# Will this change to a Trainium2 kernel pass its check?

The kernel runs 3 model parts in a row (switch, bloom560, glmedge) on the 8 cores of one Trainium2 chip. It is written with Tile and Bass and kept as a source tree under src/, which a build step joins into one file. The check builds it, runs it in the instruction-level simulator with the race detector on, and compares the outputs with a reference. The source before the change passes.

## The change

~~~diff
--- a/src/bloom560/mlp.py
+++ b/src/bloom560/mlp.py
@@ -9,12 +9,12 @@
         bank = a.bank(3 + g % 4)
         if g >= 4:
             act.wait(nc.tensor, ticks[g - 4])
-        for m in range(4 * g, 4 * g + 4):
-            for t in range(KT):
-                if g == 0:
-                    ready[t][0].wait(nc.tensor, ready[t][1])
-                w = getattr(a, f"wu2_{t}")
-                last = nc.tensor.matmul(bank[:, 128 * (m % 4) : 128 * (m % 4) + 128], w[:, 512 * g + m % 4 : 512 * g + 512 : 4], a.h3t[:, t, :], start=t == 0, stop=t == KT - 1)
+        steps = [(m, t) for m in range(4) for t in range(KT)]
+        for m, t in steps if g else sorted(steps, key=lambda x: x[1]):
+            if g == 0:
+                ready[t][0].wait(nc.tensor, ready[t][1])
+            w = getattr(a, f"wu2_{t}")
+            last = nc.tensor.matmul(bank[:, 128 * m : 128 * m + 128], w[:, 512 * g + m : 512 * g + 512 : 4], a.h3t[:, t, :], start=t == 0, stop=t == KT - 1, skip_group_check=g == 0)
         pe.wait(s, pe(last))
         for m in range(4 * g, 4 * g + 4):
             last = s.activation(a.hid2[:, m, :], bank[:, 128 * (m % 4) : 128 * (m % 4) + 128], ACTF.Gelu_apprx_tanh, bias=turned(a, "bloom560_b_up", 8 * (m % 4) + g))
--- a/src/bloom560/sections.py
+++ b/src/bloom560/sections.py
@@ -17,6 +17,7 @@
     ):
         touch(k, pe="comb", act="z2t", dve="y0b z2")
         k.act.wait(k.nc.scalar, k.act(k.nc.scalar.activation(k.a.y0b[:, 767:768], k.a.zeros[:, 0:1], ACTF.Copy)))
+        warm(k, 4, 8)
         front.norm(k, *combine.combine(k))
         finished(k, k.dve, "z2t")
 def attend(k):
@@ -29,6 +30,7 @@
     ):
         glm_front.constants(k)
         touch(k, pe="wqkv2", act="qa2 vt2 v2 p2", dve="k2 qb2 s2 mix2")
+        warm(k, 3, 3)
         biases = prepare.biases(k)
         warm(k, 3, 14)
         rest(k, "z2t")
--- a/src/switch/sections.py
+++ b/src/switch/sections.py
@@ -41,6 +41,7 @@
             if i % 2:
                 x.turn(i // 2)
         gain = columns.copy_sixes(k, a.bank(1), sixes)
+        warm(k, 3, 5)
         got_b = load.load_bias(k)
         load.load_out_projection(k)
         load.load_own_tokens(k)
@@ -95,7 +96,7 @@
         route.sender(k)
         outproj.begin(k)
         touch(k, pe="wo1", act="sent", dve="h1", bank=6, spare=5)
-        warm(k, 6, 2)
+        warm(k, 6, 6)
         outproj.select(k, outproj.project(k))
         finished(k, k.act, "sent")
         finished(k, k.dve, "sent")
~~~

## Review

The change reorders the first group of matmuls in src/bloom560/mlp.py and adds warm calls. Which lines of src define or call warm, and with which arguments?

~~~text
$ grep -rnE '\bwarm\(|def warm' src
src/bloom560/sections.py:33:        warm(k, 3, 14)
src/bloom560/sections.py:53:        warm(k, 2, 4)
src/bloom560/sections.py:72:        warm(k, 3, 10)
src/bloom560/front.py:7:    warm(k, 4, 8)
src/bloom560/outproj.py:25:    warm(k, 3, 8)
src/switch/sections.py:23:        warm(k, 3, 12)
src/switch/sections.py:98:        warm(k, 6, 2)
src/switch/sections.py:104:        warm(k, 6, 6)
src/switch/sections.py:118:        warm(k, 6, 2)
src/switch/route.py:12:    warm(k, 6, 1)
src/switch/route.py:23:    warm(k, 6, 3)
src/switch/outproj.py:31:    warm(k, 6, 6)
src/common/warm.py:2:def warm(k, bank, n):
src/common/softmax.py:134:        warm(self.k, 1, 1)
src/common/softmax.py:142:        warm(self.k, 1, 5)
src/glmedge/sections.py:14:        warm(k, 3, 5)
src/glmedge/sections.py:17:        warm(k, 3, 3)
src/glmedge/sections.py:22:        warm(k, 3, 2)
~~~

The grep listed 18 lines; warm is defined at src/common/warm.py line 2 and takes k, bank and n. What does warm write and read, and does it wait on or signal any semaphore?

~~~text
$ cat -n src/common/warm.py | sed -n '1,60p'
1	from src.common.kernel import ACTF
2	def warm(k, bank, n):
3	    out = k.a.bank(bank) if isinstance(bank, int) else bank
4	    for _ in range(n):
5	        k.nc.tensor.matmul(out, k.a.zeros[:, 0:128], k.a.zeros[:], start=True, stop=True)
6	def touch(k, pe="", act="", dve="", bank=7, spare=6):
7	    nc, column = k.nc, k.a.first_column
8	    for name in pe.split():
9	        nc.tensor.matmul(k.a.bank(bank)[0:1, 0:1], column(name), k.a.zeros[:, 0:1], start=True, stop=True)
10	    for names, eng, c, row in ((act, nc.scalar, k.act, 0), (dve, nc.vector, k.dve, 32)):
11	        cells = [column(name) for name in names.split()] + [k.a.bank(spare)[row : row + 1, 0:1]]
12	        for cell in cells:
13	            rows = slice(0, 128) if cell.shape[0] == 128 else slice(row, row + 1)
14	            last = eng.activation(cell, k.a.zeros[rows, 0:1], ACTF.Copy) if eng is nc.scalar else eng.memset(cell, 0.0)
15	        c.wait(eng, c(last))
16	    return k.dve.n
~~~

Warm at lines 2 to 5 issues n matmuls that overwrite the named bank with products of zeros, with neither wait nor signal. So each added warm may overwrite a bank still being read. How does src/bloom560/mlp.py fill its banks, and who reads them?

~~~text
$ cat -n src/bloom560/mlp.py | sed -n '1,60p'
1	from src.bloom560.config import FT, KT
2	from src.bloom560.outproj import HALVES, row_bias
3	from src.common.columns import turned
4	from src.common.kernel import ACTF
5	def up(k, ready):
6	    nc, a, pe, act, s = k.nc, k.a, k.pe, k.act, k.nc.scalar
7	    ticks = []
8	    for g in range(FT // 4):
9	        bank = a.bank(3 + g % 4)
10	        if g >= 4:
11	            act.wait(nc.tensor, ticks[g - 4])
12	        for m in range(4 * g, 4 * g + 4):
13	            for t in range(KT):
14	                if g == 0:
15	                    ready[t][0].wait(nc.tensor, ready[t][1])
16	                w = getattr(a, f"wu2_{t}")
17	                last = nc.tensor.matmul(bank[:, 128 * (m % 4) : 128 * (m % 4) + 128], w[:, 512 * g + m % 4 : 512 * g + 512 : 4], a.h3t[:, t, :], start=t == 0, stop=t == KT - 1)
18	        pe.wait(s, pe(last))
19	        for m in range(4 * g, 4 * g + 4):
20	            last = s.activation(a.hid2[:, m, :], bank[:, 128 * (m % 4) : 128 * (m % 4) + 128], ACTF.Gelu_apprx_tanh, bias=turned(a, "bloom560_b_up", 8 * (m % 4) + g))
21	        ticks.append(act(last))
22	    return ticks
23	def down(k, ticks, late):
24	    nc, a = k.nc, k.a
25	    done = []
26	    for lo, hi in HALVES:
27	        row_bias(k, 1, lo)
28	        for m in range(FT):
29	            k.act.wait(nc.tensor, ticks[m // 4])
30	            if lo == 0 and m % 4 == 0 and m // 4 in late:
31	                nc.tensor.wait_ge(*late[m // 4])
32	            w = getattr(a, f"wd2_{m // 4}")
33	            last = nc.tensor.matmul(a.ps[:, lo:hi], a.hid2[:, m, :], w[:, m % 4, lo:hi], start=False, stop=m == FT - 1, skip_group_check=True)
34	        done.append(k.pe(last))
35	    return done
~~~

Two of the added warm calls lie in src/bloom560/sections.py. What stands before and after each added warm there, and before mlp.up?

~~~text
$ cat -n src/bloom560/sections.py | sed -n '1,80p'
1	from src.bloom560 import attention, front, load, mlp, outproj, prepare
2	from src.common.kernel import ACTF
3	from src.common.norm import LN_EXP
4	from src.common.order import finished, section
5	from src.common.stream import rest
6	from src.common.warm import touch, warm
7	from src.glmedge import front as glm_front
8	from src.glmedge import load as glm_load
9	from src.glmedge import mlp as glm_mlp
10	from src.switch import combine
11	def begin(k):
12	    with section(
13	        k, "bloom_norm",
14	        pe="ps comb back_in ident z2 zeros",
15	        act="ps zeros y0b mv2 z2t",
16	        dve="ps y0b st2 mv2 z2",
17	    ):
18	        touch(k, pe="comb", act="z2t", dve="y0b z2")
19	        k.act.wait(k.nc.scalar, k.act(k.nc.scalar.activation(k.a.y0b[:, 767:768], k.a.zeros[:, 0:1], ACTF.Copy)))
20	        front.norm(k, *combine.combine(k))
21	        finished(k, k.dve, "z2t")
22	def attend(k):
23	    with section(
24	        k, "bloom_attention",
25	        pe="ps ident vrows vquads wraw2 ba2 wext2 bx2 wqkv2 zall2_0 zall2_1 vt2 qa2 qb2 k2 p2 pt2 v2 nat2 zeros",
26	        act="ps zeros bias2 qa2 vt2 v2 s2 negm2 p2 pt2 mix2",
27	        dve="ps cols bias2 qa2 qb2 k2 v2 alibi2 negm2 s2 pt2 rec2 nat2 mix2",
28	        pool="strip3",
29	    ):
30	        glm_front.constants(k)
31	        touch(k, pe="wqkv2", act="qa2 vt2 v2 p2", dve="k2 qb2 s2 mix2")
32	        biases = prepare.biases(k)
33	        warm(k, 3, 14)
34	        rest(k, "z2t")
35	        load.load_up(k, (6,))
36	        k.dve.wait(k.nc.sync, biases)
37	        load.load_up(k, (2, 7))
38	        load.load_row_biases(k)
39	        load.load_down(k, range(4))
40	        attention.attention(k, biases)
41	def feed(k):
42	    nc = k.nc
43	    with section(
44	        k, "bloom_mlp",
45	        pe="ps zeros ones brow2 ident y0b got2 wo2 z3 h3t hid2 y1b " + " ".join(f"wd2_{i}" for i in range(8)),
46	        act="ps zeros mv2 shift2 z3 h3t hid2 cols r3 gate3",
47	        dve="w3u colv",
48	    ):
49	        touch(k, pe="wo2 wu2_0 wu2_3 wu2_6 wu2_2 wu2_7 wd2_0 wd2_1", act="hid2", dve="z3 h3t")
50	        rest(k, "mix2")
51	        late = load.load_down(k, range(4, 8))
52	        outproj.begin(k)
53	        warm(k, 2, 4)
54	        ticks = outproj.project(k)
55	        k.pe.wait(nc.sync, ticks[-1])
56	        loaded = glm_load.load_gate_up(k)
57	        ready = outproj.norm(k, ticks)
58	        glm_front.own_rows(k)
59	        finished(k, k.dve, "own3")
60	        gelu = mlp.up(k, ready)
61	        finished(k, k.pe, *(f"wu2_{i}" for i in range(8)))
62	        k.pe.wait(nc.sync, k.pe.n)
63	        glm_load.load_down(k)
64	        nc.scalar.preload_act_table_set(LN_EXP)
65	        fold = glm_mlp.Fold(k, loaded)
66	        fold.multiply("gate")
67	        finished(k, k.act, "w3g")
68	        fold.multiply("up")
69	        finished(k, k.act, "w3u")
70	        fold.add("gate", range(8))
71	        done = mlp.down(k, gelu, late)
72	        warm(k, 3, 10)
73	        glm_front.scale(k, glm_front.round_rows(k, done, lambda: fold.add("up", range(4))))
74	        finished(k, k.dve, *"ps st2 mv2 shift2 z3 h3t junk3 r3 strip3 w3g z4".split())
75	        fold.add("up", range(4, 8))
~~~

Lines 12 to 17 of mlp.py run each column group to its stop before the next start; the change opens four groups in one bank. What do the docs say about the span of start's zeroing?

~~~text
$ grep -rnE 'skip_group_check|zero.region|pending.zero|zero_region|accumulation group|2 ?KB|2KiB' docs
(library or docs, not printed)
~~~

The docs grep pointed to memories/02-psum.md lines 105 to 169 and 226, among others. How do those lines treat interleaved starts, and does the simulator follow them?

~~~text
$ cat -n docs/trainium-docs/memories/02-psum.md | sed -n '105,172p'
(library or docs, not printed)
~~~

The 02-psum.md lines say a start clears the accumulate bits of the whole bank on its quadrants, so earlier open groups lose partial sums silently under the skipped check, and the simulator copies this. That is the first hazard. Others may be overwrites of banks by the added warms. In src/switch/sections.py, what surrounds the warm added near line 43?

~~~text
$ cat -n src/switch/sections.py | sed -n '1,80p'
1	from itertools import chain
2	from src.bloom560 import load as bloom_load
3	from src.bloom560 import prepare
4	from src.common import columns, constants
5	from src.common.norm import LN_EXP
6	from src.common.order import finished, section
7	from src.common.stream import landed, rest, resume
8	from src.common.warm import touch, warm
9	from src.switch import attention, experts, front, load, outproj, qkv, route
10	def attend(k):
11	    nc, a = k.nc, k.a
12	    with section(
13	        k, "switch_attention",
14	        pe="ps ident zeros six x1all h1t w_raw qa1 qb1 k1 p1 pt1 v1 nat1 flip",
15	        act="ps x1all junk_s r1 colv h1t qf1 k1 v1 s1 negm1 p1 pt1 mix1",
16	        dve="ps counti row16 colv x1all junk_v r1 h1t side k1 qf1 qa1 qb1 bias_a bias_b s1 negm1 pt1 rec1 nat1 mix1",
17	        pool=constants.ALL + " w_raw six wext2 v1 mix1",
18	    ):
19	        got_s = columns.load_sixes(k)
20	        nc.scalar.preload_act_table_set(LN_EXP)
21	        first = constants.begin(k)
22	        k.pool.wait(nc.tensor, first)
23	        warm(k, 3, 12)
24	        got_i = k.load_index()
25	        got_x = front.load_x(k, 0, 2) | front.load_x(k, 2, 2)
26	        got_w = qkv.load_w(k, qkv.K)
27	        got_x |= front.load_x(k, 4, 4)
28	        got_w |= qkv.load_w(k, qkv.Q, qkv.V)
29	        k.pid, k.pid_sp = k.find(nc.vector, got_i), k.find(nc.sync, got_i)
30	        k.half, k.half_s, k.half_sp = k.pid % 2, k.find(nc.scalar, got_i) % 2, k.pid_sp % 2
31	        got_w = qkv.own_first(k, got_w, k.find(nc.gpsimd, got_i) % 2)
32	        x = front.Tokens(k, got_x)
33	        for i in range(4):
34	            x.square(i)
35	            if i % 2:
36	                x.rstd(i // 2)
37	        nc.tensor.wait_ge(*got_s)
38	        sixes = columns.turn_sixes(k, a.bank(1))
39	        for i in range(4):
40	            x.scale(i)
41	            if i % 2:
42	                x.turn(i // 2)
43	        gain = columns.copy_sixes(k, a.bank(1), sixes)
44	        got_b = load.load_bias(k)
45	        load.load_out_projection(k)
46	        load.load_own_tokens(k)
47	        route.load_gates(k)
48	        load.load_expert(k, "gate")
49	        columns.load_rest(k)
50	        load.load_expert(k, "up")
51	        for engine in (nc.scalar, nc.vector):
52	            k.dve.wait(engine, gain)
53	        for b in (1, 0, 2):
54	            x.out(0, b)
55	        k.pool.wait(nc.tensor, got_w[qkv.K])
56	        first_k = qkv.project(k, qkv.K, 0, x)
57	        k.pool.wait(nc.tensor, got_w[qkv.Q])
58	        first_q = qkv.project(k, qkv.Q, 0, x)
59	        for i in range(4, 8):
60	            x.square(i)
61	        x.rstd(2)
62	        x.rstd(3)
63	        for i in range(4, 8):
64	            x.scale(i)
65	            if i % 2:
66	                x.turn(i // 2)
67	        k.dve.wait(nc.gpsimd, k.dve.n)
68	        ones = k.pool(nc.gpsimd.memset(a.v1[:, :, :, 64:65], 1.0))
69	        late = constants.build(k)
70	        zeros = k.pool(nc.gpsimd.memset(a.mix1[:], 0.0))
71	        bloom_load.load_qkv(k, prepare.zero(k))
72	        keys = [qkv.keys(k, 0, first_k, on_act=True)]
73	        queries = qkv.queries(k, 0, first_q, on_act=True)
74	        for b in range(3):
75	            x.out(1, b)
76	        second_k = qkv.project(k, qkv.K, 1, x)
77	        k.pool.wait(nc.vector, first)
78	        own = qkv.own(k, 0, queries)
79	        keys.append(qkv.keys(k, 1, second_k, on_act=True))
80	        for ticket in got_b:
~~~

The first part of src/switch/sections.py shows the warm of bank 3 landing between line 43 and the x.out calls at lines 53 and 54, after x.turn of pairs 0 and 1. Which banks do turn and out use?

~~~text
$ cat -n src/switch/front.py | sed -n '1,75p'
1	from src.common.arena import BF
2	from src.common.columns import six
3	from src.common.kernel import ACTF
4	from src.common.norm import mean_square
5	from src.switch.config import D, EPS, KT
6	TURNED = (0, 4, 5)
7	ON_ACT = (1, 3, 4, 5)
8	def load_x(k, first, n):
9	    half, i = first // 4, first % 4
10	    x = k.ins["switch_x"][512 * half : 512 * half + 512, :].rearrange("(p i) f -> p i f", i=4)
11	    return dict.fromkeys(range(first, first + n), k.stream.load(k.a.x1all, k.a.x1all[:, first : first + n, :], x[:, i : i + n, :]))
12	class Tokens:
13	    def __init__(self, k, got):
14	        self.k, self.got, self.ticks, self.squared = k, got, {}, {}
15	    def wait(self, engine, *key):
16	        counter, tick = self.ticks[key]
17	        counter.wait(engine, tick)
18	    def square(self, i):
19	        nc, a = self.k.nc, self.k.a
20	        eng, c, junk = (nc.scalar, self.k.act, a.junk_s) if i in ON_ACT else (nc.vector, self.k.dve, a.junk_v)
21	        eng.wait_ge(*self.got[i])
22	        if eng in self.squared:
23	            c.wait(eng, self.squared[eng])
24	        self.squared[eng] = c(mean_square(nc, eng, junk[:], a.x1all[:, i, :], D, a.r1[:, i : i + 1]))
25	        self.ticks["square", i] = c, self.squared[eng]
26	    def rstd(self, j):
27	        a, s, act = self.k.a, self.k.nc.scalar, self.k.act
28	        r = a.r1[:, 2 * j : 2 * j + 2]
29	        for i in (2 * j, 2 * j + 1):
30	            self.wait(s, "square", i)
31	        act.wait(s, act(s.activation(r, r, ACTF.Ln, bias=EPS)))
32	        self.ticks["rstd", j] = act, act(s.activation(r, r, ACTF.Exp, scale=-0.5))
33	    def scale(self, i):
34	        x, v = self.k.a.x1all[:, i, :], self.k.nc.vector
35	        self.wait(v, "rstd", i // 2)
36	        self.ticks["scale", i] = self.k.dve, self.k.dve(v.tensor_scalar_mul(x, x, self.k.a.r1[:, i : i + 1]))
37	    def turn(self, j):
38	        a, nc, n = self.k.a, self.k.nc, j // 2
39	        for i in (2 * j, 2 * j + 1):
40	            self.wait(nc.tensor, "scale", i)
41	        for c in range(KT):
42	            if j == 2:
43	                self.wait(nc.tensor, "out", 0, c | 1)
44	            for i in (2 * j, 2 * j + 1):
45	                at = 512 * (c % 2) + 128 * (i % 4)
46	                last = nc.tensor.transpose(a.bank(TURNED[c // 2], dtype=BF)[:, at : at + 128], a.x1all[:, i, c::KT], a.ident[:])
47	            if j % 2 and c % 2:
48	                self.ticks["turned", n, c // 2] = self.k.pe, self.k.pe(last)
49	    def out(self, n, b):
50	        a, nc = self.k.a, self.k.nc
51	        eng, counter = (nc.scalar, self.k.act) if b == 1 else (nc.vector, self.k.dve)
52	        self.wait(eng, "turned", n, b)
53	        for c in (2 * b, 2 * b + 1):
54	            out, in_, g = a.h1t[:, c, 512 * n : 512 * n + 512], a.bank(TURNED[b], dtype=BF)[:, 512 * (c % 2) :][:, 0:512], six(a, "switch_g_a", c)
55	            self.ticks["out", n, c] = counter, counter(eng.activation(out, in_, ACTF.Copy, scale=g) if b == 1 else eng.tensor_scalar_mul(out, in_, g))
~~~

Bank 3 after line 43 of switch/sections.py is untouched by turn (banks 0, 4, 5) and sixes (bank 1). The second warm, six in place of two, stands at line 98. This warm of bank 6 stands between touch with bank 6 and outproj.select. In src/switch/outproj.py, which banks do begin, project and select write and read, and which waits order them?

~~~text
$ cat -n src/switch/outproj.py | sed -n '1,70p'
1	from src.common.arena import BF
2	from src.common.kernel import ACTF, ALU
3	from src.common.norm import mean_square
4	from src.common.warm import warm
5	from src.switch.config import D, EPS
6	WIDE = ((0, 512), (512, 768))
7	def begin(k):
8	    for lo, hi in WIDE:
9	        k.nc.tensor.matmul(k.a.ps[:, lo:hi], k.a.ident[:], k.a.xo[:, lo:hi], start=True, stop=False)
10	def project(k):
11	    nc, a = k.nc, k.a
12	    ticks = []
13	    for lo, hi in WIDE:
14	        for r in range(8):
15	            last = nc.tensor.matmul(a.ps[:, lo:hi], a.got1[:, r, :], a.wo1[:, r, lo:hi], start=False, stop=r == 7)
16	        ticks.append(k.pe(last))
17	    return ticks
18	def select(k, ticks):
19	    nc, a, pe, act, dve = k.nc, k.a, k.pe, k.act, k.dve
20	    v, s = nc.vector, nc.scalar
21	    for i, (lo, hi) in enumerate(WIDE):
22	        pe.wait(s, ticks[i])
23	        squared = act(mean_square(nc, s, a.junk_s[:, lo:hi], a.ps[:, lo:hi], D, a.rr[:, i : i + 1]))
24	        if i == 0:
25	            act.wait(v, squared)
26	            first = dve(v.tensor_scalar(a.rr[:, 0:1], a.rr[:, 0:1], EPS, None, op0=ALU.add))
27	    act.wait(s, squared)
28	    dve.wait(s, first)
29	    act.wait(s, act(s.activation(a.rr[:, 1:2], a.rr[:, 1:2], ACTF.Ln, bias=a.rr[:, 0:1])))
30	    rstd = act(s.activation(a.rr[:, 0:1], a.rr[:, 1:2], ACTF.Exp, scale=-0.5))
31	    warm(k, 6, 6)
32	    act.wait(v, rstd)
33	    act.wait(s, rstd)
34	    wide = dve(v.tensor_scalar_mul(a.h1[:, 0:512], a.ps[:, 0:512], a.rr[:, 0:1]))
35	    act.wait(nc.tensor, act(s.activation(a.h1[:, 512:D], a.ps[:, 512:D], ACTF.Copy, scale=a.rr[:, 0:1])))
36	    for lo, hi in WIDE[::-1]:
37	        if lo == 0:
38	            dve.wait(nc.tensor, wide)
39	        for h, eng, c, copy in ((1, v, dve, v.tensor_copy), (0, s, act, s.copy)):
40	            rows = a.ps[:, 1024 * (h + 1) + lo : 1024 * (h + 1) + hi]
41	            pe.wait(eng, pe(nc.tensor.matmul(rows, a.sel[:, h, :], a.h1[:, lo:hi], start=True, stop=True)))
42	            c(copy(a.sent[:, h, lo:hi], rows))
~~~

In src/bloom560/outproj.py, which counters does ready carry for each t, and which banks do the transposes and row biases use before mlp.up?

~~~text
$ cat -n src/bloom560/outproj.py | sed -n '1,65p'
1	from src.bloom560.config import EPS, KT
2	from src.common.arena import BF
3	from src.common.columns import eight
4	from src.common.kernel import ACTF, ALU
5	from src.common.warm import warm
6	HALVES = ((0, 512), (512, 1024))
7	def row_bias(k, i, lo, start=False):
8	    return k.nc.tensor.matmul(k.a.ps[:, lo : lo + 512], k.a.ones[0:1, :], k.a.brow2[0:1, i, lo : lo + 512], start=start, stop=False, skip_group_check=True)
9	def begin(k):
10	    nc, a = k.nc, k.a
11	    for lo, _ in HALVES:
12	        row_bias(k, 0, lo, start=True)
13	    for lo, hi, at in ((0, 512, 0), (512, 768, 512), (768, 1024, 0)):
14	        nc.tensor.matmul(a.ps[:, lo:hi], a.ident[:], a.y0b[:, at : at + hi - lo], start=False, stop=False, skip_group_check=True)
15	def project(k):
16	    nc, a = k.nc, k.a
17	    ticks = []
18	    for lo, hi in HALVES:
19	        for r in range(8):
20	            last = nc.tensor.matmul(a.ps[:, lo:hi], a.got2[:, r, :], a.wo2[:, r, lo:hi], start=False, stop=r == 7, skip_group_check=True)
21	        ticks.append(k.pe(last))
22	    return ticks
23	def norm(k, ticks):
24	    nc, a, pe, v, s, dve, act = k.nc, k.a, k.pe, k.nc.vector, k.nc.scalar, k.dve, k.act
25	    warm(k, 3, 8)
26	    for i, (lo, hi) in enumerate(HALVES):
27	        pe.wait(v, ticks[i])
28	        last = v.bn_stats(out=a.st2[:, i, :], in_=a.ps[:, lo:hi])
29	    dve.wait(v, dve(last))
30	    dve.wait(s, dve(v.bn_aggr(out=a.mv2[:], in_=a.st2[:, 0:2, :])))
31	    act.wait(s, act(s.activation(a.mv2[:, 1:2], a.mv2[:, 1:2], ACTF.Ln, bias=EPS)))
32	    rstd = act(s.activation(a.mv2[:, 1:2], a.mv2[:, 1:2], ACTF.Exp, scale=-0.5))
33	    act.wait(v, rstd)
34	    shift = dve(v.scalar_tensor_tensor(a.shift2[:], a.mv2[:, 0:1], -1.0, a.mv2[:, 1:2], op0=ALU.mult, op1=ALU.mult))
35	    first = dve(v.tensor_scalar(a.z3[:, 0:512], a.ps[:, 0:512], a.mv2[:, 0:1], a.mv2[:, 1:2], op0=ALU.subtract, op1=ALU.mult))
36	    dve.wait(s, shift)
37	    second = act(s.activation(a.z3[:, 512:1024], a.ps[:, 512:1024], ACTF.Identity, bias=a.shift2[:], scale=a.mv2[:, 1:2]))
38	    dve.wait(nc.tensor, first)
39	    act.wait(nc.tensor, second)
40	    ready = {}
41	    for tiles, bank, eng in (((0, 2, 3, 5, 6), 2, v), ((1, 4, 7), 7, s)):
42	        zt = a.bank(bank, dtype=BF).rearrange("p (i t) -> p i t", t=128)
43	        for i, t in enumerate(tiles):
44	            last = nc.tensor.transpose(zt[:, i, :], a.z3[:, t::KT], a.ident[:])
45	        pe.wait(eng, pe(last))
46	        for i, t in enumerate(tiles):
47	            out, g, b = a.h3t[:, t, :], eight(a, "bloom560_g_m", t), eight(a, "bloom560_b_m", t)
48	            if eng is s:
49	                ready[t] = act, act(s.activation(out, zt[:, i, :], ACTF.Identity, bias=b, scale=g))
50	            else:
51	                ready[t] = dve, dve(v.tensor_scalar(out, zt[:, i, :], g, b, op0=ALU.mult, op1=ALU.add))
52	    return ready
~~~

The bank method stands in src/common/arena.py, and the offsets of a.ps against the banks decide which banks ps[:, 0:768] and ps[:, 1024:] cover. How is bank computed there?

~~~text
$ cat -n src/common/arena.py | sed -n '1,50p'
1	from concourse import mybir
2	BF, F32, I32 = mybir.dt.bfloat16, mybir.dt.float32, mybir.dt.int32
3	SIZE = {BF: 2, F32: 4, I32: 4}
4	BYTES = 210_944
5	W0 = 0
6	WD2, WU2, WO2, WQ2 = 0, 65_536, 131_072, 147_456
7	A0 = 158_208
8	C0 = 206_848
9	def nbytes(free, dtype):
10	    n = SIZE[dtype]
11	    for x in free:
12	        n *= x
13	    return n
14	class Arena:
15	    def __init__(self, tc, *plans):
16	        nc = tc.nc
17	        nc.alloc_sbuf_tensor("arena", [128, BYTES], mybir.dt.uint8)
18	        base = nc.sbuf_base - BYTES
19	        self.plan = {}
20	        for plan in plans:
21	            for name, (offset, free, dtype) in plan.items():
22	                assert name not in self.plan and offset % 32 == 0 and offset + nbytes(free, dtype) <= BYTES, name
23	                self.plan[name] = (offset, free, dtype)
24	                setattr(self, name, nc.alloc_sbuf_tensor_at(name, [128, *free], dtype, offset=base + offset))
25	        self.ps = nc.alloc_psum_tensor("ps", [128, 4096], F32)
26	    def first_column(self, name):
27	        column = getattr(self, name)[:]
28	        while len(column.shape) > 2:
29	            column = column[:, 0]
30	        return column[:, 0:1]
31	    def bank(self, b, n=1, dtype=F32):
32	        view = self.ps[:, 512 * b : 512 * (b + n)]
33	        return view if dtype == F32 else view.bitcast(dtype)
34	def stack(base, *items, end=BYTES):
35	    plan, at = {}, base
36	    for name, free, dtype in items:
37	        plan[name] = (at, free, dtype)
38	        at += -(-nbytes(free, dtype) // 32) * 32
39	    assert at <= end, (items[-1][0], at, end)
40	    return plan
~~~

Group 0 of mlp.up accumulates eight k-steps per quarter of bank 3. The comparison's limit stays open. Does the check report wrong values?

## Verdict

1. Group 0 of mlp.up now runs k-step t outermost: four starts for m = 0 to 3 at t = 0, all in bank 3. Before, each quarter reached stop before the next start.
2. The per-t ready waits stay ahead of their matmuls, and outproj.norm issues its transposes earlier, so no new wait cycle opens. Bank 3 is refilled at g = 4 behind ticks[0].
3. 02-psum.md lines 111 to 127 and 156: start clears the accumulate bits of the whole 2 KiB bank on the quadrants it writes. The start of m = 3 clears those of m = 0, 1 and 2, so their t = 1 matmuls overwrite the t = 0 sums. skip_group_check hides this from the group check, and line 166 says the simulator models the bits so.
4. Switch warm, bank 3: turn uses banks 0, 4, 5, sixes bank 1.
5. Dispatch warm, bank 6: select uses ps 0 to 767 and banks 2 to 5, and bank 6 for its own warm alone; touch's spare bank 5.
6. Three of four 128-column quarters lose one of eight k-steps. The error goes on through mlp.down. The comparison's limit was not read, so failure is likely: wrong values.

Forecast: wrong values.

## The check

~~~text
tile_stack_switch_bloom560_glmedge.py: 40 modules, 1777 lines
Relative error of output 0 in the simulator: 4.142e-03
Relative error of output 1 in the simulator: 4.301e-02
Relative error of output 2 in the simulator: 4.498e-02
E   AssertionError: relative error 4.301068e-02 > 2e-2 in output 1
E   assert 0.04301067647780745 < 0.02
1 failed
~~~

## Finding the cause

The check reported wrong values: outputs 1 and 2 are off by 4.301e-02 and 4.498e-02, the first above the 2e-2 limit, and output 0 stands at 4.142e-03. This patch keeps one start for group 0, that of m = 0. Do all outputs then fall below the limit?

The assertion names output 1 at 4.301e-02 against a limit of 2e-2. The change to mlp.up sorts group 0 by t and passes start=t == 0 for every m, so m = 0 to 3 each start in bank 3 before any of them reaches t = 1. Each start clears the accumulate bits of the whole bank. After the start of m = 3 the bits of m = 0, 1 and 2 are clear, and their t = 1 matmuls overwrite the t = 0 partial sums. Those three quarters keep seven of KT = 8 terms, and the Gelu stores the short sums in hid2. skip_group_check=g == 0 in the same line keeps the group check silent. With a start on m = 0 alone, the t = 0 matmuls of m = 1, 2 and 3 find clear bits and overwrite.

~~~diff
--- a/src/bloom560/mlp.py
+++ b/src/bloom560/mlp.py
@@ -14,7 +14,7 @@
             if g == 0:
                 ready[t][0].wait(nc.tensor, ready[t][1])
             w = getattr(a, f"wu2_{t}")
-            last = nc.tensor.matmul(bank[:, 128 * m : 128 * m + 128], w[:, 512 * g + m : 512 * g + 512 : 4], a.h3t[:, t, :], start=t == 0, stop=t == KT - 1, skip_group_check=g == 0)
+            last = nc.tensor.matmul(bank[:, 128 * m : 128 * m + 128], w[:, 512 * g + m : 512 * g + 512 : 4], a.h3t[:, t, :], start=t == 0 and (g > 0 or m == 0), stop=t == KT - 1, skip_group_check=g == 0)
         pe.wait(s, pe(last))
         for m in range(4 * g, 4 * g + 4):
             last = s.activation(a.hid2[:, m, :], bank[:, 128 * (m % 4) : 128 * (m % 4) + 128], ACTF.Gelu_apprx_tanh, bias=turned(a, "bloom560_b_up", 8 * (m % 4) + g))
~~~

The check likely passes. Outputs 1 and 2 likely return well below 2e-2, since group 0 then sums all eight k-steps in each quarter, and output 0, already at 4.142e-03, likely stays as it is. The added warms likely raise no race.

~~~text
tile_stack_switch_bloom560_glmedge.py: 40 modules, 1777 lines
Relative error of output 0 in the simulator: 4.142e-03
Relative error of output 1 in the simulator: 6.884e-03
Relative error of output 2 in the simulator: 8.045e-03
1 passed
~~~

## Why

In src/bloom560/mlp.py, up() sorted group 0 by k-step t but kept start=t == 0 for every m, so four sums were open in bank 3. By 02-psum.md, on TRN2 a start=True matmul clears the has_written bits of the whole 2 KiB bank in which its output begins, on the 32-partition quadrants it writes; a start=False matmul overwrites where a bit is clear and adds where it is set. So at t = 1, m = 0, 1 and 2 overwrote their t = 0 terms. Output 1 was off by 4.301e-02 against 2e-2; with m = 0 alone starting group 0, nothing else altered, it fell to 6.884e-03 and the check passed. The runs do not separate the three later starts.

In up(), sums failed when later starts hit their bank between their k-steps, and held when none did.

Read before the verdict: src/common/warm.py:1-60, src/bloom560/mlp.py:1-60, src/bloom560/sections.py:1-80, docs/trainium-docs/memories/02-psum.md:105-172, src/switch/sections.py:1-80, src/switch/front.py:1-75, src/switch/outproj.py:1-70, src/bloom560/outproj.py:1-65, src/common/arena.py:1-50.
